# Will this change to a Trainium2 kernel pass its check?

The kernel runs 3 model parts in a row (switch, bloom560, glmedge) on the 8 cores of one Trainium2 chip. It is written with Tile and Bass and kept as a source tree under src/, which a build step joins into one file. The check builds it, runs it in the instruction-level simulator with the race detector on, and compares the outputs with a reference. The source before the change passes.

## The change

~~~diff
--- a/src/bloom560/attention.py
+++ b/src/bloom560/attention.py
@@ -7,7 +7,7 @@
     def __init__(self, k, projections):
         super().__init__(k)
         a, self.projections = k.a, projections
-        self.key, self.v = a.k2, a.v2
+        self.key, self.values = a.k2, a.v2
         self.s, self.p, self.pt, self.nat, self.negm, self.rec, self.back = a.s2, a.p2, a.pt2, a.nat2, a.negm2, a.rec2, a.ident
     def wait_for(self, c, *what):
         for m in what:
--- a/src/common/columns.py
+++ b/src/common/columns.py
@@ -10,13 +10,13 @@
     return bunch(k, [(k.a.six, k.a.six[i : i + 1, 0 : vec[name].shape[0]], vec[name].unsqueeze(0)) for i, name in enumerate(SIXES)])
 def load_rest(k):
     a, st, ins = k.a, k.stream, k.ins
-    got = [st.load(a.eight, a.eight[i : i + 1, :], ins[name][:].unsqueeze(0)) for i, name in enumerate(EIGHTS[:2])]
-    got.append(st.load(a.eight, a.eight[2:4, :], ins["glmedge_g_m"][:].rearrange("(h f) -> h f", h=2)))
-    got.append(st.load(a.sloperow, a.sloperow[0:1, :], ins["bloom560_slope"][:].unsqueeze(0)))
+    for i, name in enumerate(EIGHTS[:2]):
+        st.load(a.eight, a.eight[i : i + 1, :], ins[name][:].unsqueeze(0))
+    st.load(a.eight, a.eight[2:4, :], ins["glmedge_g_m"][:].rearrange("(h f) -> h f", h=2))
+    st.load(a.sloperow, a.sloperow[0:1, :], ins["bloom560_slope"][:].unsqueeze(0))
     for i, name in enumerate(ROWS):
         st.load(a.vrows, a.vrows[i : i + 1, :], ins[name][:].unsqueeze(0))
     st.load(a.vquads, a.vquads[0:8, :], ins[QUADS][:].rearrange("(c f) -> c f", c=8))
-    return got
 def put(k, out, at, rows, x, m=128):
     return k.nc.tensor.matmul(out[0:m, at : at + rows], x, k.a.ident[0:rows, 0:rows], start=True, stop=True)
 def turn_sixes(k, out):
--- a/src/common/softmax.py
+++ b/src/common/softmax.py
@@ -12,7 +12,7 @@
         i, n, at = i + m, n - m, at + 128 * m
     return pairs
 class Units:
-    key = v = s = p = pt = nat = negm = rec = back = None
+    key = values = s = p = pt = nat = negm = rec = back = None
     units = on_dve = ()
     def __init__(self, k):
         self.k, self.t, self.last = k, {}, len(self.units) - 1
@@ -76,7 +76,7 @@
             self.wait(nc.tensor, "sent", u - 8)
         if u == self.last:
             self.wait(nc.tensor, "sent", u - 7)
-        out, v, n = k.a.bank(bank)[:, 128 * place : 128 * place + 65], self.v[:].rearrange("p j h e -> p j (h e)"), self.units[u][2] // 128
+        out, v, n = k.a.bank(bank)[:, 128 * place : 128 * place + 65], self.values[:].rearrange("p j h e -> p j (h e)"), self.units[u][2] // 128
         for i, lo, hi, _ in self.halves(u):
             self.wait(nc.tensor, "copy", u, i)
             for j in range(lo, hi):
--- a/src/switch/attention.py
+++ b/src/switch/attention.py
@@ -6,15 +6,13 @@
     on_dve = (1, 3, 5, 7, 9)
     def __init__(self, k, tokens, ones, ready, late):
         super().__init__(k)
-        self.late = late
+        self.late, self.v1 = late, {}
         a = k.a
-        self.key, self.v = a.k1, a.v1
+        self.key, self.values = a.k1, a.v1
         self.s, self.p, self.pt, self.nat, self.negm, self.rec, self.back = a.s1, a.p1, a.pt1, a.nat1, a.negm1, a.rec1, a.flip
         self.tokens, self.ones, self.ready = tokens, ones, ready
-    def first_v(self):
-        qkv.project_v(self.k, 1, self.tokens, range(2))
-    def second_v(self):
-        self.v1 = qkv.values(self.k, 1, qkv.project_v(self.k, 1, self.tokens, range(2, 4)), self.ones)
+    def v(self, n):
+        self.v1[n] = qkv.values(self.k, n, qkv.project_v(self.k, n, self.tokens, range(4)), self.ones)
     def second_q(self):
         k = self.k
         tick = qkv.queries(k, 1, qkv.project(k, qkv.Q, 1, self.tokens), on_act=False)
@@ -26,12 +24,12 @@
             counter.wait(self.k.nc.tensor, tick)
         super().score(u)
     def turn(self, u, *only):
-        if u == 1:
-            self.k.act.wait(self.k.nc.tensor, self.v1)
+        if u < 2:
+            self.k.act.wait(self.k.nc.tensor, self.v1[u])
         super().turn(u, *only)
     def mix(self, u):
         if u == 0:
-            self.k.act.wait(self.k.nc.tensor, self.v1)
+            self.k.act.wait(self.k.nc.tensor, self.v1[1])
         super().mix(u)
     def send(self, first, n, on_act=False):
         for engine, tick in zip((self.k.nc.tensor, self.k.nc.vector, self.k.nc.scalar), (*self.late, self.late[1])):
@@ -52,7 +50,7 @@
         return spread(Shifted(k.a.mix1[64:128, :, :], half * 64), i, n, turned)
     def run(self):
         super().run({
-            (1, "score"): self.first_v, (2, "score"): self.second_v, (3, "score"): self.second_q, (6, "mix"): self.shared_q,
+            (0, "score"): lambda: self.v(0), (1, "score"): lambda: self.v(1), (3, "score"): self.second_q, (6, "mix"): self.shared_q,
         })
 class Shifted:
     def __init__(self, tile, at):
--- a/src/switch/qkv.py
+++ b/src/switch/qkv.py
@@ -40,7 +40,7 @@
     return k.dve(k.nc.vector.tensor_scalar_mul(k.a.qa1[:, cols], k.a.qf1[:, cols], k.a.side[:, 0:1]))
 def shared(k):
     return k.dve(k.nc.vector.tensor_scalar_mul(k.a.qb1[:], k.a.qf1[:, bass.ds(k.half * 512, 512)], k.a.side[:, 1:2]))
-VALUES = (2, 5)
+VALUES = (4, 5)
 def project_v(k, n, tokens, parts):
     nc, a = k.nc, k.a
     for i in parts:
--- a/src/switch/sections.py
+++ b/src/switch/sections.py
@@ -11,9 +11,9 @@
     nc, a = k.nc, k.a
     with section(
         k, "switch_attention",
-        pe="ps ident zeros ones six eight sloperow x1all h1t w_raw qa1 qb1 k1 p1 pt1 v1 nat1 flip",
+        pe="ps ident zeros six x1all h1t w_raw qa1 qb1 k1 p1 pt1 v1 nat1 flip",
         act="ps x1all junk_s r1 colv h1t qf1 k1 v1 s1 negm1 p1 pt1 mix1",
-        dve="ps counti row16 colv ba2 bx2 x1all junk_v r1 h1t side k1 qf1 qa1 qb1 bias_a bias_b s1 negm1 pt1 rec1 nat1 mix1",
+        dve="ps counti row16 colv x1all junk_v r1 h1t side k1 qf1 qa1 qb1 bias_a bias_b s1 negm1 pt1 rec1 nat1 mix1",
         pool=constants.ALL + " w_raw six wext2 v1 mix1",
     ):
         got_s = columns.load_sixes(k)
@@ -24,7 +24,6 @@
         got_i = k.load_index()
         got_x = front.load_x(k, 0, 2) | front.load_x(k, 2, 2) | front.load_x(k, 4, 4)
         got_w = qkv.load_w(k)
-        got_r = columns.load_rest(k)
         k.pid, k.pid_sp = k.find(nc.vector, got_i), k.find(nc.sync, got_i)
         k.half, k.half_s, k.half_sp = k.pid % 2, k.find(nc.scalar, got_i) % 2, k.pid_sp % 2
         got_w = qkv.own_first(k, got_w, k.find(nc.gpsimd, got_i) % 2)
@@ -45,7 +44,7 @@
         load.load_own_tokens(k)
         route.load_gates(k)
         load.load_expert(k, "gate")
-        load.load_expert(k, "up")
+        columns.load_rest(k)
         for engine in (nc.scalar, nc.vector):
             k.dve.wait(engine, gain)
         for b in (1, 0, 2):
@@ -72,28 +71,23 @@
         for b in range(3):
             x.out(1, b)
         second_k = qkv.project(k, qkv.K, 1, x)
-        landed(nc.tensor, *got_r)
-        rest_turned = columns.turn_rest(k, a.bank(7))
         k.pool.wait(nc.vector, first)
         own = qkv.own(k, 0, queries)
-        columns.copy_rest(k, a.bank(7), rest_turned)
-        k.pool.wait(nc.tensor, got_w[qkv.V])
-        keys[0][0].wait(nc.tensor, keys[0][1])
-        first_v = qkv.project_v(k, 0, x, range(4))
         keys.append(qkv.keys(k, 1, second_k, on_act=True))
-        first_v = qkv.values(k, 0, first_v, ones)
         for ticket in got_b:
             nc.vector.wait_ge(*ticket)
-        attention.Attention(k, x, ones, {0: [*keys, (k.dve, own)], 1: [(k.act, first_v)]}, (late, zeros)).run()
+        k.pool.wait(nc.tensor, got_w[qkv.V])
+        attention.Attention(k, x, ones, {0: [*keys, (k.dve, own)]}, (late, zeros)).run()
 def dispatch(k):
     a = k.a
     with section(
         k, "switch_dispatch",
-        pe="ps ident selg compact xo got1 wo1 sel h1 zeros below mown owner mine ones split blocks nrowb",
+        pe="ps ident selg compact xo got1 wo1 sel h1 zeros below mown owner mine ones split blocks nrowb six eight sloperow",
         act="ps zeros junk_s rr h1",
-        dve="ps gown mown rank sel pos16 selg gall mall sums mine owner split nrow nrowb cnt row16 val compact count comb expand h1 rr",
+        dve="ps gown mown rank sel pos16 selg gall mall sums mine owner split nrow nrowb cnt row16 val compact count comb expand h1 rr colv ba2 bx2",
     ):
         rest(k, "mix1")
+        load.load_expert(k, "up")
         bloom_load.load_up(k, (0, 1))
         route.masks(k)
         route.sender(k)
@@ -104,9 +98,11 @@
         finished(k, k.act, "sent")
         finished(k, k.dve, "sent")
         resume(k)
-        warm(k, 6, 10)
+        rows = columns.turn_rest(k, a.bank(7)[:, 420:])
+        warm(k, 6, 6)
         route.gated(k)
         route.turn(k, route.receiver(k))
+        columns.copy_rest(k, a.bank(7)[:, 420:], rows)
 def expert(k):
     nc, a = k.nc, k.a
     with section(
~~~

## Review

Nothing has been printed yet apart from the change itself, which moves the value projections, the rest-row loads and the up-weight load. In what order do the sections of src/switch/sections.py, which the change edits, issue the loads, the turns and the projections?

~~~text
$ cat -n src/switch/sections.py | sed -n '1,80p'
1	from itertools import chain
2	from src.bloom560 import load as bloom_load
3	from src.bloom560 import prepare
4	from src.common import columns, constants
5	from src.common.norm import LN_EXP
6	from src.common.order import finished, section
7	from src.common.stream import landed, rest, resume
8	from src.common.warm import touch, warm
9	from src.switch import attention, experts, front, load, outproj, qkv, route
10	def attend(k):
11	    nc, a = k.nc, k.a
12	    with section(
13	        k, "switch_attention",
14	        pe="ps ident zeros ones six eight sloperow x1all h1t w_raw qa1 qb1 k1 p1 pt1 v1 nat1 flip",
15	        act="ps x1all junk_s r1 colv h1t qf1 k1 v1 s1 negm1 p1 pt1 mix1",
16	        dve="ps counti row16 colv ba2 bx2 x1all junk_v r1 h1t side k1 qf1 qa1 qb1 bias_a bias_b s1 negm1 pt1 rec1 nat1 mix1",
17	        pool=constants.ALL + " w_raw six wext2 v1 mix1",
18	    ):
19	        got_s = columns.load_sixes(k)
20	        nc.scalar.preload_act_table_set(LN_EXP)
21	        first = constants.begin(k)
22	        k.pool.wait(nc.tensor, first)
23	        warm(k, 3, 12)
24	        got_i = k.load_index()
25	        got_x = front.load_x(k, 0, 2) | front.load_x(k, 2, 2) | front.load_x(k, 4, 4)
26	        got_w = qkv.load_w(k)
27	        got_r = columns.load_rest(k)
28	        k.pid, k.pid_sp = k.find(nc.vector, got_i), k.find(nc.sync, got_i)
29	        k.half, k.half_s, k.half_sp = k.pid % 2, k.find(nc.scalar, got_i) % 2, k.pid_sp % 2
30	        got_w = qkv.own_first(k, got_w, k.find(nc.gpsimd, got_i) % 2)
31	        x = front.Tokens(k, got_x)
32	        for i in range(4):
33	            x.square(i)
34	            if i % 2:
35	                x.rstd(i // 2)
36	        nc.tensor.wait_ge(*got_s)
37	        sixes = columns.turn_sixes(k, a.bank(1))
38	        for i in range(4):
39	            x.scale(i)
40	            if i % 2:
41	                x.turn(i // 2)
42	        gain = columns.copy_sixes(k, a.bank(1), sixes)
43	        got_b = load.load_bias(k)
44	        load.load_out_projection(k)
45	        load.load_own_tokens(k)
46	        route.load_gates(k)
47	        load.load_expert(k, "gate")
48	        load.load_expert(k, "up")
49	        for engine in (nc.scalar, nc.vector):
50	            k.dve.wait(engine, gain)
51	        for b in (1, 0, 2):
52	            x.out(0, b)
53	        k.pool.wait(nc.tensor, got_w[qkv.K])
54	        first_k = qkv.project(k, qkv.K, 0, x)
55	        k.pool.wait(nc.tensor, got_w[qkv.Q])
56	        first_q = qkv.project(k, qkv.Q, 0, x)
57	        for i in range(4, 8):
58	            x.square(i)
59	        x.rstd(2)
60	        x.rstd(3)
61	        for i in range(4, 8):
62	            x.scale(i)
63	            if i % 2:
64	                x.turn(i // 2)
65	        k.dve.wait(nc.gpsimd, k.dve.n)
66	        ones = k.pool(nc.gpsimd.memset(a.v1[:, :, :, 64:65], 1.0))
67	        late = constants.build(k)
68	        zeros = k.pool(nc.gpsimd.memset(a.mix1[:], 0.0))
69	        bloom_load.load_qkv(k, prepare.zero(k))
70	        keys = [qkv.keys(k, 0, first_k, on_act=True)]
71	        queries = qkv.queries(k, 0, first_q, on_act=True)
72	        for b in range(3):
73	            x.out(1, b)
74	        second_k = qkv.project(k, qkv.K, 1, x)
75	        landed(nc.tensor, *got_r)
76	        rest_turned = columns.turn_rest(k, a.bank(7))
77	        k.pool.wait(nc.vector, first)
78	        own = qkv.own(k, 0, queries)
79	        columns.copy_rest(k, a.bank(7), rest_turned)
80	        k.pool.wait(nc.tensor, got_w[qkv.V])
~~~

Lines 1 to 80 give the order in switch_attention as far as line 80: load_rest at line 27, turn_rest into bank 7 at 76, copy_rest at 79. The rest of the file was not in that output. What order do the lines after 80 give for dispatch and expert?

~~~text
$ cat -n src/switch/sections.py | sed -n '80,130p'
80	        k.pool.wait(nc.tensor, got_w[qkv.V])
81	        keys[0][0].wait(nc.tensor, keys[0][1])
82	        first_v = qkv.project_v(k, 0, x, range(4))
83	        keys.append(qkv.keys(k, 1, second_k, on_act=True))
84	        first_v = qkv.values(k, 0, first_v, ones)
85	        for ticket in got_b:
86	            nc.vector.wait_ge(*ticket)
87	        attention.Attention(k, x, ones, {0: [*keys, (k.dve, own)], 1: [(k.act, first_v)]}, (late, zeros)).run()
88	def dispatch(k):
89	    a = k.a
90	    with section(
91	        k, "switch_dispatch",
92	        pe="ps ident selg compact xo got1 wo1 sel h1 zeros below mown owner mine ones split blocks nrowb",
93	        act="ps zeros junk_s rr h1",
94	        dve="ps gown mown rank sel pos16 selg gall mall sums mine owner split nrow nrowb cnt row16 val compact count comb expand h1 rr",
95	    ):
96	        rest(k, "mix1")
97	        bloom_load.load_up(k, (0, 1))
98	        route.masks(k)
99	        route.sender(k)
100	        outproj.begin(k)
101	        touch(k, pe="wo1", act="sent", dve="h1", bank=6, spare=5)
102	        warm(k, 6, 2)
103	        outproj.select(k, outproj.project(k))
104	        finished(k, k.act, "sent")
105	        finished(k, k.dve, "sent")
106	        resume(k)
107	        warm(k, 6, 10)
108	        route.gated(k)
109	        route.turn(k, route.receiver(k))
110	def expert(k):
111	    nc, a = k.nc, k.a
112	    with section(
113	        k, "switch_experts",
114	        pe="ps sent_in compact hc w_e_gate w_e_up hid1 w_e_down expand eo zeros",
115	        act="ps zeros colv hc relu1 eo back wraw2 wqkv2",
116	        dve="ps colv cnt ncmax flag hc relu1 hid1 eo back alibi2 wqkv2 wext2",
117	        pool="hid1 alibi2",
118	    ):
119	        touch(k, pe="compact", act="hc relu1", dve="hid1", spare=5)
120	        warm(k, 6, 2)
121	        tail = k.pool(nc.gpsimd.memset(a.hid1[:, :, experts.SLOTS :], 0.0))
122	        got_down = load.load_expert(k, "down")
123	        bloom_load.load_out_projection(k)
124	        bloom_load.load_up(k, (3, 4, 5))
125	        ready = experts.compaction(k)
126	        aside = chain(prepare.alongside(k), route.overflow(k))
127	        hid = experts.gate_up(k, ready, aside)
128	        for _ in aside:
129	            pass
130	        experts.expand(k, hid, experts.down(k, hid, tail, got_down))
~~~

The section file hands bank 7 to turn_rest and copy_rest, and the change moves load_rest, turn_rest and copy_rest. Which tiles, waits and column offsets do load_rest, turn_rest and copy_rest use in src/common/columns.py?

~~~text
$ cat -n src/common/columns.py | sed -n '1,60p'
1	from src.common.arena import BF
2	from src.common.stream import bunch
3	SIXES, EIGHTS = ("bloom560_g_a", "bloom560_b_a", "switch_g_m", "switch_g_a"), ("bloom560_g_m", "bloom560_b_m", "glmedge_g_m", "glmedge_g_m")
4	EXT, EIGHT, SLOPE = 24, 36, 68
5	QUADS, ROWS = "bloom560_b_up", ("bloom560_b_q", "bloom560_b_k", "bloom560_b_v")
6	AT = {QUADS: 0} | {name: 32 + i for i, name in enumerate(ROWS)}
7	NT = 32 + len(ROWS)
8	def load_sixes(k):
9	    vec = {name: k.ins[name][:] for name in SIXES}
10	    return bunch(k, [(k.a.six, k.a.six[i : i + 1, 0 : vec[name].shape[0]], vec[name].unsqueeze(0)) for i, name in enumerate(SIXES)])
11	def load_rest(k):
12	    a, st, ins = k.a, k.stream, k.ins
13	    got = [st.load(a.eight, a.eight[i : i + 1, :], ins[name][:].unsqueeze(0)) for i, name in enumerate(EIGHTS[:2])]
14	    got.append(st.load(a.eight, a.eight[2:4, :], ins["glmedge_g_m"][:].rearrange("(h f) -> h f", h=2)))
15	    got.append(st.load(a.sloperow, a.sloperow[0:1, :], ins["bloom560_slope"][:].unsqueeze(0)))
16	    for i, name in enumerate(ROWS):
17	        st.load(a.vrows, a.vrows[i : i + 1, :], ins[name][:].unsqueeze(0))
18	    st.load(a.vquads, a.vquads[0:8, :], ins[QUADS][:].rearrange("(c f) -> c f", c=8))
19	    return got
20	def put(k, out, at, rows, x, m=128):
21	    return k.nc.tensor.matmul(out[0:m, at : at + rows], x, k.a.ident[0:rows, 0:rows], start=True, stop=True)
22	def turn_sixes(k, out):
23	    for i in range(6):
24	        last = put(k, out, 4 * i, 4, k.a.six[0:4, i:768:6])
25	    return k.pe(last)
26	def copy_sixes(k, out, tick):
27	    k.pe.wait(k.nc.vector, tick)
28	    return k.dve(k.nc.vector.tensor_copy(k.a.colv[:, 0:EXT], out[:, 0:EXT]))
29	def turn_rest(k, out):
30	    a = k.a
31	    for i in range(6):
32	        put(k, out, EXT + 2 * i, 2, a.six[0:2, 768 + i : 768 + i + 6 * 42 + 1 : 6], 43)
33	    for i in range(8):
34	        put(k, out, EIGHT + 4 * i, 4, a.eight[0:4, i::8])
35	    return k.pe(k.nc.tensor.matmul(out[:, SLOPE : SLOPE + 2], a.ones[0:1, :], a.sloperow[0:1, :], start=True, stop=True))
36	def copy_rest(k, out, tick):
37	    a, v = k.a, k.nc.vector
38	    k.pe.wait(v, tick)
39	    v.tensor_copy(a.colv[0:43, EXT:EIGHT], out[0:43, EXT:EIGHT])
40	    v.tensor_copy(a.bx2[0:43, :], out[0:43, EXT + 1 : EIGHT : 2])
41	    v.tensor_copy(a.ba2[:], a.colv[:, 1:EXT:4])
42	    return k.dve(v.tensor_copy(a.colv[:, EIGHT:], out[:, EIGHT : SLOPE + 2]))
43	def six(a, name, i):
44	    at = 4 * i + SIXES.index(name)
45	    return a.colv[:, at : at + 1]
46	def ext(a, name, i):
47	    at = EXT + 2 * i + SIXES.index(name)
48	    return a.colv[0:43, at : at + 1]
49	def eight(a, name, i, half=0):
50	    at = EIGHT + 4 * i + EIGHTS.index(name) + half
51	    return a.colv[:, at : at + 1]
52	def slope(a, head):
53	    return a.colv[:, SLOPE + head : SLOPE + head + 1]
54	def turn(k, out):
55	    a, t, n, out = k.a, k.nc.tensor, len(ROWS), out.bitcast(BF)
56	    for i in range(4):
57	        t.transpose(out[:, 8 * i : 8 * i + 8], a.vquads[0:8, i::4], a.ident[0:8, 0:8])
58	    return t.transpose(out[:, 32:NT], a.vrows[0:n, :], a.ident[0:n, 0:n])
59	def turned(a, name, i=0):
60	    return a.cols[:, AT[name] + i : AT[name] + i + 1]
~~~

The columns file shows turn_rest writing up to column 69 of its bank view, and load_rest returning tickets that the change drops. Open hazards: eight, sloperow and six read with no wait, bank 7 shared. What do load, landed, rest and resume order?

~~~text
$ cat -n src/common/stream.py | sed -n '1,32p'
1	RING = 8
2	class Stream:
3	    def __init__(self, tc):
4	        self.queue = tc.nc.sync
5	        self.ring = [tc.alloc_semaphore(f"load{i}") for i in range(RING)]
6	        self.next, self.counts, self.done = 0, [0] * RING, {}
7	    def reset(self):
8	        self.counts, self.done = [0] * RING, {}
9	    def load(self, tensor, out, in_):
10	        i = self.next
11	        self.next = (i + 1) % RING
12	        sem = self.ring[i]
13	        if self.counts[i]:
14	            self.queue.wait_ge(sem, self.counts[i])
15	        self.queue.dma_start(out=out, in_=in_).then_inc(sem, 16)
16	        self.counts[i] += 16
17	        self.done.setdefault((sem, self.counts[i]), []).append(tensor[:])
18	        return sem, self.counts[i]
19	def bunch(k, loads):
20	    for _, out, in_ in loads:
21	        k.nc.scalar.dma_start(out=out, in_=in_).then_inc(k.bunch, 16)
22	    ticket = k.bunch, 16 * len(loads)
23	    k.stream.done.setdefault(ticket, []).extend(tensor[:] for tensor, _, _ in loads)
24	    return ticket
25	def landed(engine, *tickets):
26	    for sem, count in tickets:
27	        engine.wait_ge(sem, count)
28	def rest(k, name):
29	    k.stream.load(getattr(k.a, name), k.a.first_column(name)[0:1, :], k.ins["bloom560_b_o"][0:1].unsqueeze(0))
30	def resume(k):
31	    k.act.wait(k.stream.queue, k.act.n)
32	    k.dve.wait(k.stream.queue, k.dve.n)
~~~

The columns file gives the writes of turn_rest, but not who orders its section entries. What do section and finished in src/common/order.py do with the tile lists for pe, act, dve and pool?

~~~text
$ cat -n src/common/order.py | sed -n '1,32p'
1	from contextlib import contextmanager
2	class Counter:
3	    def __init__(self, tc, name, engine):
4	        self.sem, self.engine, self.n = tc.alloc_semaphore(name), engine, 0
5	        self.seen = {}
6	    def __call__(self, ins, by=1):
7	        ins.then_inc(self.sem, by)
8	        self.n += by
9	        return self.n
10	    def wait(self, engine, tick):
11	        if tick > self.seen.get(engine, 0):
12	            engine.wait_ge(self.sem, tick)
13	            self.seen[engine] = tick
14	    def reset(self):
15	        self.n, self.seen = 0, {}
16	def finished(k, counter, *names):
17	    k.early.setdefault((counter.sem, counter.n), []).extend(getattr(k.a, x)[:] for x in names)
18	@contextmanager
19	def section(k, name, **uses):
20	    counters = dict(pe=k.pe, act=k.act, dve=k.dve, pool=k.pool)
21	    for c in counters.values():
22	        c.reset()
23	    k.stream.reset()
24	    k.early, done = {}, {}
25	    with k.tc.tile_critical(name=name, done=done):
26	        yield
27	        for which, names in uses.items():
28	            c = counters[which]
29	            assert c.n, (name, which)
30	            done.setdefault((c.sem, c.n), []).extend(getattr(k.a, x)[:] for x in names.split())
31	        for key, tensors in (*k.early.items(), *k.stream.done.items()):
32	            done.setdefault(key, []).extend(tensors)
~~~

The columns file does not show the attention units. What does src/common/softmax.py do with banks and the waits before each unit?

~~~text
$ cat -n src/common/softmax.py | sed -n '1,80p'
1	from src.common.arena import BF
2	from src.common.kernel import ACTF, ALU
3	from src.common.warm import warm
4	COLUMNS = (slice(0, 65), slice(65, 130))
5	def spread(half, i, n, turned):
6	    if n == 4:
7	        return [(half.rearrange("p s (b j) -> p b s j", b=2), turned.rearrange("p (b s j) -> p b s j", b=2, s=8))]
8	    pairs, at = [], 0
9	    while n:
10	        m, b, s = 2 - i % 2 if n > 1 else 1, i // 2, 4 * (i % 2)
11	        pairs.append((half[:, s : s + 4 * m, 32 * b : 32 * b + 32], turned[:, at : at + 128 * m].rearrange("p (s j) -> p s j", j=32)))
12	        i, n, at = i + m, n - m, at + 128 * m
13	    return pairs
14	class Units:
15	    key = v = s = p = pt = nat = negm = rec = back = None
16	    units = on_dve = ()
17	    def __init__(self, k):
18	        self.k, self.t, self.last = k, {}, len(self.units) - 1
19	    def wait(self, engine, *key):
20	        counter, tick = self.t[key]
21	        counter.wait(engine, tick)
22	    def place(self, u):
23	        return self.units[u][1] % 4
24	    def mixed(self, u):
25	        return (6 + u // 4 % 2 if u < self.last else 7 - u // 4 % 2), self.place(u)
26	    def halves(self, u):
27	        n = self.units[u][2] // 128
28	        mid = (n + 1) // 2 if u == self.last else n
29	        return [(i, lo, hi, bank) for i, lo, hi, bank in ((0, 0, mid, 4 + u % 2), (1, mid, n, 0)) if lo < hi]
30	    def score(self, u):
31	        k, nc, (head, tile, n) = self.k, self.k.nc, self.units[u]
32	        if u >= 2:
33	            self.wait(nc.tensor, "max", u - 2)
34	        out = k.a.bank(2 * (u % 2), 2)
35	        for x in range(0, n, 512):
36	            last = nc.tensor.matmul(out[:, x : min(n, x + 512)], self.q(head, tile), self.key[:, x : min(n, x + 512)], start=True, stop=True)
37	        self.t["score", u] = k.pe, k.pe(last)
38	    def maximum(self, u):
39	        k, v, (head, tile, n) = self.k, self.k.nc.vector, self.units[u]
40	        self.wait(v, "score", u)
41	        if u >= 2:
42	            self.wait(v, "exp", u - 2, 0)
43	        self.t["max", u] = k.dve, k.dve(v.tensor_tensor_reduce(
44	            out=self.s[:, u % 2, 0:n], in0=k.a.bank(2 * (u % 2), 2)[:, 0:n], in1=self.bias(head, tile, n), scale=-1.0, scalar=3.0e38,
45	            op0=ALU.add, op1=ALU.min, accum_out=self.negm[:, u : u + 1],
46	        ))
47	    def exp(self, u):
48	        k, s = self.k, self.k.nc.scalar
49	        self.wait(s, "max", u)
50	        if u >= 2:
51	            self.wait(s, "turn", u - 2, 0)
52	        for i, lo, hi, _ in self.halves(u):
53	            x = slice(128 * lo, 128 * hi)
54	            self.t["exp", u, i] = k.act, k.act(s.activation(self.p[:, u % 2, x], self.s[:, u % 2, x], ACTF.Exp, bias=self.negm[:, u : u + 1], scale=-1.0))
55	    def turn(self, u, only=slice(None)):
56	        k, nc = self.k, self.k.nc
57	        for i, lo, hi, bank in self.halves(u)[only]:
58	            self.wait(nc.tensor, "exp", u, i)
59	            if u >= 2:
60	                self.wait(nc.tensor, *(("max", u - 1) if i else ("copy", u - 2, 0)))
61	            for j in range(lo, hi):
62	                last = nc.tensor.transpose(k.a.bank(bank, dtype=BF)[:, 128 * (j - lo) : 128 * (j - lo) + 128], self.weights(self.p[:, u % 2, :], j), k.a.ident[:])
63	            self.t["turn", u, i] = k.pe, k.pe(last)
64	    def copy(self, u):
65	        k, nc = self.k, self.k.nc
66	        on_dve = u in self.on_dve or u == self.last
67	        eng, c, copy = (nc.vector, k.dve, nc.vector.tensor_copy) if on_dve else (nc.scalar, k.act, nc.scalar.copy)
68	        for i, lo, hi, bank in self.halves(u):
69	            self.wait(eng, "turn", u, i)
70	            if u >= 2 and not i:
71	                self.wait(eng, "mix", u - 2)
72	            self.t["copy", u, i] = c, c(copy(self.pt[:, u % 2, 128 * lo : 128 * hi], k.a.bank(bank, dtype=BF)[:, 0 : 128 * (hi - lo)]))
73	    def mix(self, u):
74	        k, nc, (bank, place), taken = self.k, self.k.nc, self.mixed(u), COLUMNS[self.units[u][0]]
75	        if u % 4 == 0 and u >= 8:
76	            self.wait(nc.tensor, "sent", u - 8)
77	        if u == self.last:
78	            self.wait(nc.tensor, "sent", u - 7)
79	        out, v, n = k.a.bank(bank)[:, 128 * place : 128 * place + 65], self.v[:].rearrange("p j h e -> p j (h e)"), self.units[u][2] // 128
80	        for i, lo, hi, _ in self.halves(u):
~~~

The columns file does not touch the value projection, whose banks the change moves from 2 and 5 to 4 and 5. Which banks do the projections in src/switch/qkv.py use and what do they wait for?

~~~text
$ cat -n src/switch/qkv.py | sed -n '1,56p'
1	import concourse.bass as bass
2	from src.common.kernel import ACTF
3	from src.switch.config import KT
4	Q, K, V = range(3)
5	def natural(half):
6	    return half.rearrange("p (i t q) -> p t q i", i=4, q=32)
7	def tiles(half, back=False):
8	    x = half.rearrange("p (t u) -> p t u", t=4)
9	    return (x[:, :, ::-1] if back else x).rearrange("p t (q i) -> p t q i", i=4)
10	def load_w(k):
11	    a, ins = k.a, k.ins
12	    return {m: k.stream.load(a.w_raw, a.w_raw[:, m, :, :], ins[f"switch_w_{'qkv'[m]}"][:, :].rearrange("(p k) c -> p k c", p=128)) for m in (K, Q, V)}
13	def own_first(k, got, half):
14	    g, w, ticks = k.nc.gpsimd, k.a.w_raw, {}
15	    for m in (K, Q, V):
16	        g.wait_ge(*got[m])
17	        ticks[m] = k.pool(g.tensor_copy(w[:, m, :, 0:64], w[:, m, :, bass.ds(half * 128, 64)]))
18	    return ticks
19	def heads(k, m, t):
20	    return k.a.w_raw[:, m, t, 0:128]
21	def project(k, m, n, tokens):
22	    nc, a = k.nc, k.a
23	    for t in range(KT):
24	        tokens.wait(nc.tensor, "out", n, t)
25	        last = nc.tensor.matmul(a.bank({Q: 6, K: 2}[m] + n), heads(k, m, t), a.h1t[:, t, 512 * n : 512 * n + 512], start=t == 0, stop=t == KT - 1)
26	    return k.pe(last)
27	def keys(k, n, projected, on_act):
28	    nc, out, in_ = k.nc, tiles(k.a.k1[:, 512 * n : 512 * n + 512]), natural(k.a.bank(2 + n))
29	    eng, c, copy = (nc.scalar, k.act, nc.scalar.copy) if on_act else (nc.vector, k.dve, nc.vector.tensor_copy)
30	    k.pe.wait(eng, projected)
31	    return c, c(copy(out, in_))
32	def queries(k, n, projected, on_act):
33	    nc, out, in_ = k.nc, tiles(k.a.qf1[:, 512 * n : 512 * n + 512], back=True), natural(k.a.bank(6 + n))
34	    eng, c = (nc.scalar, k.act) if on_act else (nc.vector, k.dve)
35	    k.pe.wait(eng, projected)
36	    return c, c(eng.activation(out, in_, ACTF.Copy, scale=0.125) if on_act else eng.tensor_scalar_mul(out, in_, 0.125))
37	def own(k, n, ready):
38	    cols = slice(512 * n, 512 * n + 512)
39	    ready[0].wait(k.nc.vector, ready[1])
40	    return k.dve(k.nc.vector.tensor_scalar_mul(k.a.qa1[:, cols], k.a.qf1[:, cols], k.a.side[:, 0:1]))
41	def shared(k):
42	    return k.dve(k.nc.vector.tensor_scalar_mul(k.a.qb1[:], k.a.qf1[:, bass.ds(k.half * 512, 512)], k.a.side[:, 1:2]))
43	VALUES = (2, 5)
44	def project_v(k, n, tokens, parts):
45	    nc, a = k.nc, k.a
46	    for i in parts:
47	        at = 512 * n + 128 * i
48	        for t in range(KT):
49	            tokens.wait(nc.tensor, "out", n, t)
50	            last = nc.tensor.matmul(a.bank(VALUES[n])[:, 128 * i : 128 * i + 128], a.h1t[:, t, at : at + 128], heads(k, V, t), start=t == 0, stop=t == KT - 1)
51	    return k.pe(last)
52	def values(k, n, projected, ones):
53	    a, s = k.a, k.nc.scalar
54	    k.pe.wait(s, projected)
55	    k.pool.wait(s, ones)
56	    return k.act(s.copy(a.v1[:, 4 * n : 4 * n + 4, :, 0:64], a.bank(VALUES[n]).rearrange("p (i h c) -> p i h c", i=4, h=2)))
~~~

Softmax lines 29 to 63 put the turn of even units in bank 4 and of odd ones in bank 5, except the last unit's second half, which line 29 puts in bank 0; qkv.py moves V 0 into bank 4. Hazard: bank 4 still held by something before. In what order do run's hooks and the remaining waits come after line 80?

~~~text
$ cat -n src/common/softmax.py | sed -n '80,142p'
80	        for i, lo, hi, _ in self.halves(u):
81	            self.wait(nc.tensor, "copy", u, i)
82	            for j in range(lo, hi):
83	                last = nc.tensor.matmul(out, self.pt[:, u % 2, 128 * j : 128 * j + 128], v[:, j, taken], start=j == 0, stop=j == n - 1)
84	        self.t["mix", u] = k.pe, k.pe(last)
85	    def places(self, first, n):
86	        lo = min(self.mixed(u)[1] for u in range(first, first + n))
87	        return slice(lo, lo + n)
88	    def normalize(self, first, n):
89	        k, v, at = self.k, self.k.nc.vector, self.places(first, n)
90	        out = k.a.bank(self.mixed(first)[0]).rearrange("p (u e) -> p u e", u=4)[:, at, :]
91	        self.wait(v, "mix", first + n - 1)
92	        k.dve.wait(v, k.dve(v.reciprocal(self.rec[:, at], out[:, :, 64])))
93	        self.t["nat", first] = k.dve, k.dve(v.tensor_tensor(self.nat[:, at, :], out[:, :, 0:64], self.rec[:, at].unsqueeze(2).broadcast_to([128, n, 64]), op=ALU.mult))
94	    def send(self, first, n, on_act=False):
95	        k, nc, at, head = self.k, self.k.nc, self.places(first, n), self.units[first][0]
96	        self.wait(nc.tensor, "nat", first)
97	        turned = k.a.bank(self.mixed(first)[0], dtype=BF)[0:64, 0:512]
98	        for u in range(at.start, at.stop):
99	            last = nc.tensor.transpose(turned[:, 128 * u : 128 * u + 128], self.nat[:, u, :], self.back[:])
100	        eng, c = (nc.scalar, k.act) if on_act else (nc.vector, k.dve)
101	        k.pe.wait(eng, k.pe(last))
102	        for out, in_ in self.sent(first // 4, at.start, n, turned[:, 128 * at.start : 128 * at.stop], on_act):
103	            last = self.deliver(eng, head, out, in_, on_act)
104	        self.t["sent", first] = c, c(last)
105	    def deliver(self, eng, head, out, in_, on_act):
106	        return eng.copy(out, in_) if on_act else eng.tensor_copy(out, in_)
107	    def run(self, beside):
108	        n = self.last + 1
109	        for step in range(n):
110	            at = lambda place: beside[step, place]() if (step, place) in beside else None
111	            self.score(step)
112	            self.maximum(step)
113	            if step >= 1:
114	                self.exp(step - 1)
115	            at("score")
116	            if step >= 2:
117	                self.turn(step - 2)
118	                self.copy(step - 2)
119	            at("turn")
120	            if step >= 3:
121	                self.mix(step - 3)
122	            at("mix")
123	            if step % 4 == 3 and step >= 7:
124	                self.normalize(step - 7, 4)
125	            if step % 4 == 0 and step >= 8:
126	                self.send(step - 8, 4)
127	        self.exp(n - 1)
128	        self.turn(n - 2)
129	        self.copy(n - 2)
130	        self.turn(n - 1, slice(0, 1))
131	        self.mix(n - 3)
132	        self.turn(n - 1, slice(1, 2))
133	        self.copy(n - 1)
134	        warm(self.k, 1, 1)
135	        self.send(n - 8, 4, on_act=True)
136	        self.mix(n - 2)
137	        self.normalize(n - 4, 3)
138	        self.mix(n - 1)
139	        self.send(n - 4, 3, on_act=True)
140	        self.normalize(n - 1, 1)
141	        self.send(n - 1, 1)
142	        warm(self.k, 1, 5)
~~~

Attention.turn waits for v1 before unit 1 in the old code, and for v1[u] in the new. Which banks do the token turns, squares and outs of src/switch/front.py use, and which waits protect bank 4?

~~~text
$ cat -n src/switch/front.py | sed -n '1,55p'
1	from src.common.arena import BF
2	from src.common.columns import six
3	from src.common.kernel import ACTF
4	from src.common.norm import mean_square
5	from src.switch.config import D, EPS, KT
6	TURNED = (0, 4, 5)
7	ON_ACT = (1, 3, 4, 5)
8	def load_x(k, first, n):
9	    half, i = first // 4, first % 4
10	    x = k.ins["switch_x"][512 * half : 512 * half + 512, :].rearrange("(p i) f -> p i f", i=4)
11	    return dict.fromkeys(range(first, first + n), k.stream.load(k.a.x1all, k.a.x1all[:, first : first + n, :], x[:, i : i + n, :]))
12	class Tokens:
13	    def __init__(self, k, got):
14	        self.k, self.got, self.ticks, self.squared = k, got, {}, {}
15	    def wait(self, engine, *key):
16	        counter, tick = self.ticks[key]
17	        counter.wait(engine, tick)
18	    def square(self, i):
19	        nc, a = self.k.nc, self.k.a
20	        eng, c, junk = (nc.scalar, self.k.act, a.junk_s) if i in ON_ACT else (nc.vector, self.k.dve, a.junk_v)
21	        eng.wait_ge(*self.got[i])
22	        if eng in self.squared:
23	            c.wait(eng, self.squared[eng])
24	        self.squared[eng] = c(mean_square(nc, eng, junk[:], a.x1all[:, i, :], D, a.r1[:, i : i + 1]))
25	        self.ticks["square", i] = c, self.squared[eng]
26	    def rstd(self, j):
27	        a, s, act = self.k.a, self.k.nc.scalar, self.k.act
28	        r = a.r1[:, 2 * j : 2 * j + 2]
29	        for i in (2 * j, 2 * j + 1):
30	            self.wait(s, "square", i)
31	        act.wait(s, act(s.activation(r, r, ACTF.Ln, bias=EPS)))
32	        self.ticks["rstd", j] = act, act(s.activation(r, r, ACTF.Exp, scale=-0.5))
33	    def scale(self, i):
34	        x, v = self.k.a.x1all[:, i, :], self.k.nc.vector
35	        self.wait(v, "rstd", i // 2)
36	        self.ticks["scale", i] = self.k.dve, self.k.dve(v.tensor_scalar_mul(x, x, self.k.a.r1[:, i : i + 1]))
37	    def turn(self, j):
38	        a, nc, n = self.k.a, self.k.nc, j // 2
39	        for i in (2 * j, 2 * j + 1):
40	            self.wait(nc.tensor, "scale", i)
41	        for c in range(KT):
42	            if j == 2:
43	                self.wait(nc.tensor, "out", 0, c | 1)
44	            for i in (2 * j, 2 * j + 1):
45	                at = 512 * (c % 2) + 128 * (i % 4)
46	                last = nc.tensor.transpose(a.bank(TURNED[c // 2], dtype=BF)[:, at : at + 128], a.x1all[:, i, c::KT], a.ident[:])
47	            if j % 2 and c % 2:
48	                self.ticks["turned", n, c // 2] = self.k.pe, self.k.pe(last)
49	    def out(self, n, b):
50	        a, nc = self.k.a, self.k.nc
51	        eng, counter = (nc.scalar, self.k.act) if b == 1 else (nc.vector, self.k.dve)
52	        self.wait(eng, "turned", n, b)
53	        for c in (2 * b, 2 * b + 1):
54	            out, in_, g = a.h1t[:, c, 512 * n : 512 * n + 512], a.bank(TURNED[b], dtype=BF)[:, 512 * (c % 2) :][:, 0:512], six(a, "switch_g_a", c)
55	            self.ticks["out", n, c] = counter, counter(eng.activation(out, in_, ACTF.Copy, scale=g) if b == 1 else eng.tensor_scalar_mul(out, in_, g))
~~~

The dispatch section now issues turn_rest between resume and route.gated. Which banks and columns do sender, gated, receiver and turn in src/switch/route.py use, and which waits do they hold?

~~~text
$ cat -n src/switch/route.py | sed -n '1,76p'
1	import concourse.bass as bass
2	from src.common.arena import BF
3	from src.common.kernel import ALU, AX, src
4	from src.common.warm import warm
5	from src.switch.config import SLOTS, WINDOW
6	def load_gates(k):
7	    g, st, a = k.ins["switch_gates"], k.stream, k.a
8	    st.load(a.gall, a.gall[:], g[:, :].rearrange("(p i) c -> p i c", i=8))
9	    st.load(a.gown, a.gown[:], src(g, k.pid_sp * 256, (2048, 4), (8, 32), (1, 8)))
10	def masks(k):
11	    nc, a, v, dve, ps = k.nc, k.a, k.nc.vector, k.dve, k.a.bank(7)
12	    warm(k, 6, 1)
13	    v.tensor_scalar(a.mown[:], a.gown[:], 0.0, None, op0=ALU.not_equal)
14	    dve.wait(v, dve(v.tensor_scalar(a.mall[:], a.gall[:], 0.0, None, op0=ALU.not_equal)))
15	    dve.wait(v, dve(v.tensor_reduce(a.sums[:], a.mall[:].rearrange("p i c -> p c i"), axis=AX.X, op=ALU.add)))
16	    v.tensor_copy(a.mine[:, 0:1], a.sums[:, bass.ds(k.pid, 1)])
17	    dve.wait(nc.tensor, dve(v.tensor_tensor(a.split[:], a.owner[:, :, 0:8], a.sums[:].unsqueeze(1).broadcast_to([128, 8, 8]), op=ALU.mult)))
18	    nc.tensor.matmul(ps[:, 0:8], a.below[:], a.mown[:], start=True, stop=True)
19	    nc.tensor.matmul(ps[:, 16:17], a.owner[:].rearrange("p d j -> p (d j)"), a.mine[:, 0:1], start=True, stop=True)
20	    k.pe.wait(v, k.pe(nc.tensor.matmul(ps[0:1, 64:128], a.ones[:, 0:1], a.split[:].rearrange("p r c -> p (r c)"), start=True, stop=True)))
21	def sender(k):
22	    nc, a, v, dve, pe, ps = k.nc, k.a, k.nc.vector, k.dve, k.pe, k.a.bank(7)
23	    warm(k, 6, 3)
24	    dve(v.tensor_copy(a.nrowb[:, 0:1], ps[:, 16:17]))
25	    v.tensor_copy(a.nrow[:, 0:1], ps[:, 16:17])
26	    v.tensor_copy(a.cnt[0:1, :], ps[0:1, 64:128])
27	    ranks = dve(v.scalar_tensor_tensor(a.rank[:], ps[:, 0:8], 1.0, a.mown[:], op0=ALU.add, op1=ALU.mult))
28	    dve.wait(nc.tensor, ranks)
29	    before = pe(nc.tensor.matmul(ps[:, 17:18], a.blocks[:], a.nrowb[:, 0:1], start=True, stop=True))
30	    dve.wait(v, ranks)
31	    dve.wait(v, dve(v.tensor_scalar(a.rank[:], a.rank[:], -1.0, None, op0=ALU.add)))
32	    wide = lambda x: x.unsqueeze(2).broadcast_to([128, 8, 16])
33	    for h in range(2):
34	        sel, pos = a.sel[:, h, :].rearrange("p (c j) -> p c j", c=8), a.pos16[:, h, :].unsqueeze(1).broadcast_to([128, 8, 16])
35	        last = v.tensor_tensor(sel, wide(a.rank[:]), pos, op=ALU.is_equal)
36	    dve(last)
37	    pe.wait(v, before)
38	    dve(v.tensor_copy(a.nrow[:, 1:2], ps[:, 17:18]))
39	def gated(k):
40	    a, v = k.a, k.nc.vector
41	    for h in range(2):
42	        sel, selg = (x[:, h, :].rearrange("p (c j) -> p c j", c=8) for x in (a.sel, a.selg))
43	        last = v.tensor_tensor(selg, sel, a.gown[:].unsqueeze(2).broadcast_to([128, 8, 16]), op=ALU.mult)
44	    return k.dve(last)
45	def receiver(k):
46	    a, v, dve = k.a, k.nc.vector, k.dve
47	    dve.wait(v, dve.n)
48	    v.tensor_scalar(a.val[:, 0, :], a.row16[:], a.nrow[:, 0:1], None, op0=ALU.is_lt)
49	    dve.wait(v, dve(v.tensor_scalar(a.val[:, 1, :], a.row16[:], a.nrow[:, 1:2], 1.0, op0=ALU.add, op1=ALU.add)))
50	    dve.wait(v, dve(v.tensor_tensor(a.val[:, 0, :], a.val[:, 0, :], a.val[:, 1, :], op=ALU.mult)))
51	    dve.wait(v, dve(v.tensor_scalar(a.val[:, 0, :], a.val[:, 0, :], -1.0, None, op0=ALU.add)))
52	    v.tensor_scalar(a.compact[:, 0, :], a.count[:], a.val[:, 0, 0:1], None, op0=ALU.is_equal)
53	    return dve(v.tensor_scalar(a.compact[:, 1, :], a.count[:], a.val[:, 0, 1:2], None, op0=ALU.is_equal))
54	def overflow(k):
55	    a, v, dve = k.a, k.nc.vector, k.dve
56	    one = lambda i: a.ncmax[0:1, i : i + 1]
57	    dve.wait(v, dve.n)
58	    v.tensor_reduce(one(9), a.cnt[0:1, :], axis=AX.X, op=ALU.max)
59	    dve.wait(v, dve(v.tensor_reduce(a.ncmax[0:1, 0:8], a.cnt[0:1, :].rearrange("p (r c) -> p c r", c=8), axis=AX.X, op=ALU.add)))
60	    dve.wait(v, dve(v.tensor_reduce(one(8), a.ncmax[0:1, 0:8], axis=AX.X, op=ALU.max)))
61	    dve.wait(v, dve(v.tensor_scalar(one(8), one(8), float(SLOTS), None, op0=ALU.is_gt)))
62	    dve.wait(v, dve(v.tensor_scalar(one(9), one(9), float(WINDOW), None, op0=ALU.is_gt)))
63	    dve.wait(v, dve(v.tensor_tensor(one(10), one(8), one(9), op=ALU.max)))
64	    dve(v.tensor_copy(a.flag[0:1, 0:1], one(10)))
65	    yield
66	def turn(k, ready):
67	    nc, a, v = k.nc, k.a, k.nc.vector
68	    bank = a.bank(7, dtype=BF)
69	    k.dve.wait(nc.tensor, ready)
70	    for h in range(2):
71	        nc.tensor.transpose(bank[:, 128 * h : 128 * h + 128], a.selg[:, h, :], a.ident[:])
72	        for s in range(2):
73	            last = nc.tensor.transpose(bank[:, 256 + 256 * s + 128 * h : 384 + 256 * s + 128 * h], a.compact[:, h, 128 * s : 128 * s + 128], a.ident[:])
74	    k.pe.wait(v, k.pe(last))
75	    v.tensor_copy(a.comb[:].rearrange("p h t -> p (h t)"), bank[:, 0:256])
76	    k.dve(v.tensor_copy(a.expand[:].rearrange("p s h t -> p (s h t)"), bank[:, 256:768]))
~~~

Route uses bank 7 up to BF column 768, which is float 384, below the new view at 420. V0 in bank 4 follows second_k, which waits for all out(1) ticks. Open: cross-section waits for six, eight, sloperow, colv. Which lines of the docs tell how tile_critical waits on entry, and what done means for tiles named in it?

~~~text
$ grep -rnE 'tile_critical|critical' docs
(library or docs, not printed)
~~~

In docs, 02-tile.md lines 118 to 155 describe critical sections. What does an engine wait for on entry when done is given?

~~~text
$ cat -n docs/trainium-docs/programming-models/02-tile.md | sed -n '116,176p'
(library or docs, not printed)
~~~

By that page, where done= lists the tensors at true values, an instruction of a body is held by Tile until earlier use of the tensors it touches is over; the order inside a body is left to the kernel. So eight, six, sloperow and colv likely get waits in dispatch. Does the check agree that the changed kernel passes?

## Verdict

1. Change: both V projections move into attention steps 0 and 1, V0 from bank 2 to bank 4; the rest rows load later, and are turned in dispatch at bank 7 column 420; w_e_up loads in dispatch.
2. Banks 4 and 5: tokens use them (front.py 6, 49-55). second_k (sections.py 74, qkv.py 24) waits for every out(1) tick before V0. Afterwards turn(0) and turn(1) wait for v1[u], and mix(0) for v1[1]. Score(1) in banks 2 and 3 is covered by both key ticks in ready[0]. No wait cycle appears in softmax.py 109-126.
3. Lost wait on got_r: by the Tile page, under done= with true values, a body instruction waits for earlier listed work on its tensors; stream.done lists eight and sloperow, bunch and pool list six, act and dve list colv.
4. Bank 7: Route.turn ends at float column 768/2 = 384, below 420; 420+70 = 490 fits 512. copy_rest follows a later tensor tick.
5. w_e_up: the heaviest risk is its queue place behind rest; its reader, gate_up, comes in expert, so no cycle.

Forecast: passes.

## The check

~~~text
tile_stack_switch_bloom560_glmedge.py: 40 modules, 1772 lines
Relative error of output 0 in the simulator: 4.142e-03
Relative error of output 1 in the simulator: 6.884e-03
Relative error of output 2 in the simulator: 8.045e-03
1 passed
~~~

## What the pass rests on

The check agreed: 1 passed, with relative errors of 4.142e-03, 6.884e-03 and 8.045e-03. Softmax lines 32 to 36 show that score(1) writes banks 2 and 3 with no wait of its own on unit 0. Does the check fail once V0 goes back to bank 2?

VALUES puts V0 in bank 4, which unit 0's turn takes only at step 2, behind exp(0) on the scalar engine. In bank 2, score(1) follows V0 directly on the tensor engine: ready holds no entry for 1 any more and Units.score waits only from u = 2. Its first matmul writes all 512 columns of bank 2 while qkv.values reads them on the scalar engine, and nothing orders the two. The run should stop with the race detector's error on ps.

~~~diff
--- a/src/switch/qkv.py
+++ b/src/switch/qkv.py
@@ -40,7 +40,7 @@
     return k.dve(k.nc.vector.tensor_scalar_mul(k.a.qa1[:, cols], k.a.qf1[:, cols], k.a.side[:, 0:1]))
 def shared(k):
     return k.dve(k.nc.vector.tensor_scalar_mul(k.a.qb1[:], k.a.qf1[:, bass.ds(k.half * 512, 512)], k.a.side[:, 1:2]))
-VALUES = (4, 5)
+VALUES = (2, 5)
 def project_v(k, n, tokens, parts):
     nc, a = k.nc, k.a
     for i in parts:
~~~

The build should succeed and the simulator should stop with a RaceCondition on PSUM bank 2, between the scalar copy in qkv.values (qkv.py line 56) and the score matmul (softmax.py line 36).

~~~text
tile_stack_switch_bloom560_glmedge.py: 40 modules, 1772 lines
E   concourse.bass_interp.WorkerRaceCondition: Worker process crashed during simulation: 1 (exit code 1), 2 (exit code 1), 3 (exit code 1), 4 (exit code 1), 5 (exit code 1), 6 (exit code 1), 7 (exit code 1), 8 (exit code 1)
E   Worker 1 raised bass_rust.PsumBankConflict: PSUM bank conflict (core 0): Activation READ(ps) and the earlier PE WRITE(ps) both use PSUM bank 2, partitions 0-31, and nothing orders them: the earlier instruction is PE instruction #111 and engine Activation is only synchronized with PE instructions through #110. Two engines may not access one 2048-byte PSUM bank within the same 32-partition quadrant at the same time, reads included and whether or not their bytes overlap (here partitions 0-127 on PE and 0-127 on Activation): the bank is one single-ported RAM per partition and the hardware does not arbitrate. On trn2 the NEFF runs to completion and NRT reports TRAINIUM_NC_ERROR_TYPE_PSUM_COLLISION (NRT_EXEC_COMPLETED_WITH_ERR, code 1004), a colliding read can return corrupted data and a colliding Activation or DVE write is mostly dropped; measured for every pairing of a PE write, an Activation read or write and a DVE read or write in one block, clean across quadrants and across banks. Order the two with a semaphore wait, or put them on different banks. (neuron-cc's scheduler fences su
E   Prior Instruction I-640 :  PE Matmult out=[dt.float32@ps_set+1024:[[4096, 128], [1, 512]]] in=[dt.bfloat16@timed_kernel/k1_125_set:[[1024, 128], [1, 512]], dt.bfloat16@timed_kernel/qa1_124_set+128:[[1024, 128], [1, 128]]] start_tensor_calc=True stop_tensor_calc=True tile_size=(128, 128) tile_position=(0, 0)  layer=timed_kernel
E   Current Instruction I-639 : ACT TensorCopy wait:S[pool]>=7 out=[dt.bfloat16@timed_kernel/v1_126_set:[[1040, 128], [65, 8], [1, 64]]] in=[dt.float32@ps_set+1024:[[4096, 128], [1, 512]]]  update:S[act]++1 layer=timed_kernel
E   Prior WRITE AP: PhysicalAccessPattern(ap=[[4096, 128], [1, 512]], offset=1024, dtype=dt.float32, dynamic_ap_info=None, memref='ps', memsetref='ps_set', shape_register=None, bass_ap=None)
E   Current READ AP: PhysicalAccessPattern(ap=[[4096, 128], [1, 512]], offset=1024, dtype=dt.float32, dynamic_ap_info=None, memref='ps', memsetref='ps_set', shape_register=None, bass_ap=None)
E   Prior Instruction Traceback:
E     File "test_sim_stack_switch_bloom560_glmedge.py", line 1161, in test_tile_stack_switch_bloom560_glmedge
E       _rtest()
E     File "test_sim_stack_switch_bloom560_glmedge.py", line 867, in test_tile_stack_switch_bloom560_glmedge
E       _ret = tile_stack_switch_bloom560_glmedge_kernel(tc, ins, outs)
E     File "src/main.py:29, in tile_stack_switch_bloom560_glmedge_kernel
E       schedule__run(k)
E     File "src/schedule.py:12, in schedule__run
E       switch_sections__attend(k)
E     File "src/switch/sections.py:80, in switch_sections__attend
E       switch_attention__Attention(k, x, ones, {0: [*keys, (k.dve, own)]}, (late, zeros)).run()
E     File "src/switch/attention.py:52, in run
E       super().run({
E     File "src/common/softmax.py:111, in run
E       self.score(step)
E     File "src/switch/attention.py:25, in score
E       super().score(u)
E     File "src/common/softmax.py:36, in score
E       last = nc.tensor.matmul(out[:, x : min(n, x + 512)], self.q(head, tile), self.key[:, x : min(n, x + 512)], start=True, stop=True)
E   Current Instruction Traceback:
E     File "test_sim_stack_switch_bloom560_glmedge.py", line 1161, in test_tile_stack_switch_bloom560_glmedge
E       _rtest()
E     File "test_sim_stack_switch_bloom560_glmedge.py", line 867, in test_tile_stack_switch_bloom560_glmedge
E       _ret = tile_stack_switch_bloom560_glmedge_kernel(tc, ins, outs)
E     File "src/main.py:29, in tile_stack_switch_bloom560_glmedge_kernel
E       schedule__run(k)
E     File "src/schedule.py:12, in schedule__run
E       switch_sections__attend(k)
E     File "src/switch/sections.py:80, in switch_sections__attend
E       switch_attention__Attention(k, x, ones, {0: [*keys, (k.dve, own)]}, (late, zeros)).run()
E     File "src/switch/attention.py:52, in run
E       super().run({
E     File "src/common/softmax.py:115, in run
E       at("score")
...
E       self.v1[n] = switch_qkv__values(self.k, n, switch_qkv__project_v(self.k, n, self.tokens, range(4)), self.ones)
E     File "src/switch/qkv.py:56, in switch_qkv__values
E       return k.act(s.copy(a.v1[:, 4 * n : 4 * n + 4, :, 0:64], a.bank(switch_qkv__VALUES[n]).rearrange("p (i h c) -> p i h c", i=4, h=2)))
E   (The other workers' errors are in this exception's `raised`, and on stderr.)
1 failed
~~~

## Why

The change drops the entry for unit 1 from ready, so score(1) in src/common/softmax.py follows V0 on the tensor engine with no wait for the copy in qkv.values. score(1) takes banks 2 and 3, while VALUES in src/switch/qkv.py now puts V0 in bank 4, next written by turn(0), which waits for v1[0] and exp(0). Setting only VALUES back to (2, 5) made the run fail with PsumBankConflict on bank 2, between the copy at qkv.py line 56 and the matmul at softmax.py line 36. The runs do not isolate the wait on v1[0], the later rest rows or the w_e_up load.

Here V0 in bank 2 held while score(1) waited for the tick of V0's copy, V0 in bank 4 held without that wait, and V0 in bank 2 without it failed.

Read before the verdict: src/switch/sections.py:1-80, src/switch/sections.py:80-130, src/common/columns.py:1-60, src/common/stream.py:1-32, src/common/order.py:1-32, src/common/softmax.py:1-80, src/switch/qkv.py:1-56, src/common/softmax.py:80-142, src/switch/front.py:1-55, src/switch/route.py:1-76, docs/trainium-docs/programming-models/02-tile.md:116-176.
